# Will this change to a Trainium2 kernel pass its check?

The kernel runs 3 model parts in a row (ditxl, bertb, codegen350) on the 8 cores of one Trainium2 chip. It is written with Tile and Bass and kept as a source tree under src/, which a build step joins into one file. The check builds it, runs it in the instruction-level simulator with the race detector on, and compares the outputs with a reference. The source before the change passes.

## The change

~~~diff
--- a/src/bertb/layer.py
+++ b/src/bertb/layer.py
@@ -9,7 +9,6 @@
 PE = "S0 S1 S2 S3 T0 S4 T1 S5 T2 X0 T3 T4 T5 X1"
 DVE = "S0 S1 S2 T0 S3 T1 S4 T2 S5 T3 X0 T4 T5 X1"
 def run(c):
-    codegen.early_up(c)
     qkv.values_sp(c)
     loads.late(c)
     codegen.run(c)
--- a/src/codegen350/loads.py
+++ b/src/codegen350/loads.py
@@ -16,10 +16,9 @@
             src = past[first : first + n].rearrange("b h (p s) e -> p (b h) (s e)", s=4)
             dst = out[32 * j : 32 * j + 32, n * part : n * part + n].rearrange("p i h f -> p (i h) f")
             issue(c, AT[f"{name}{part}{j}"], dst, src)
-def early_down(c):
+def early(c):
     issue_parts(c, EARLY, "next_down", 2, c.a["cw_down"][:], c.x["codegen350_w_down"][:, :].rearrange("(k p) c -> p k c", p=128))
-def early_up(c):
-    c.sp.wait_ge(c.s.rx_rs2, PER_SEND)
+    c.sp.wait_ge(c.s.u_pe, 10)
     issue_parts(c, EARLY, "next_up", 2, c.a["cw_up"][:], c.x["codegen350_w_up"][:, :].rearrange("(k p) c -> p k c", p=128))
 def run(c):
     a, x, s = c.a, c.x, c.s
--- a/src/ditxl/layer.py
+++ b/src/ditxl/layer.py
@@ -8,14 +8,14 @@
 from src.ditxl.plan import BANKS
 AF = mybir.ActivationFunctionType
 SENDS = 7
-MLP_PE, MLP_DVE = "D0 D1 U0 D2 U1 W U2", "D0 D1 U0 D2 U1 U2"
+MLP_PE, MLP_DVE = "D0 D1 D2 D3 D4 U0 D5 U1 W U2", "D0 D1 D2 D3 D4 U0 D5 U1 U2"
 ATTN_PE = "N0 N1 R0 N2 N3 R1 N4 N5 R2 M S0 S1 S2 T0 S3 T1 S4 T2 S5 T3 S6 T4 S7 T5 S8 X0 T6 S9 T7 S10 T8 S11 T9 T10 T11 X1"
 ATTN_ACT = "N0 N1 N2 N3 N4 N5 E0 E1 E2 E3 T2 E4 E5 E6 T5 E7 E8 E9 T8 E10 E11 T11"
 ATTN_DVE = "R0 R1 R2 M S0 S1 S2 T0 S3 T1 S4 S5 T3 S6 T4 S7 S8 X0 T6 S9 T7 S10 S11 T9 T10 X1 N"
 def run(c):
     loads.first(c)
     bertb.early(c)
-    codegen350.early_down(c)
+    codegen350.early(c)
     pool(c)
     pe(c)
     act(c)
@@ -61,8 +61,8 @@
     proj.act(c)
     preload(c, AF.Gelu_apprx_tanh)
     mlp.up_act(c)
-    for i in range(3):
-        mlp.down_out(c, i, 1)
+    for n in range(6):
+        mlp.down_out(c, n, 1)
 def dve(c):
     mod.silu_dve(c)
     for n in range(2):
@@ -77,5 +77,5 @@
     steps(c, ATTN_DVE, table)
     gates.dve(c)
     proj.dve(c)
-    steps(c, MLP_DVE, {"D": lambda c, i: mlp.down_out(c, i, 0), "U": mlp.sum_dve})
+    steps(c, MLP_DVE, {"D": lambda c, n: mlp.down_out(c, n, 0), "U": mlp.sum_dve})
 
--- a/src/ditxl/mlp.py
+++ b/src/ditxl/mlp.py
@@ -42,26 +42,28 @@
         out = c.a["dhidT"][0 : HT[m], m, :].rearrange("p (c r t) -> p r c t", c=6, r=8)[:, 4 * half : 4 * half + 4]
         bias = c.a["cols"][0 : HT[m], COL_UP + m : COL_UP + m + 1]
         c.act.activation(out, ps, AF.Gelu_apprx_tanh, bias=bias).then_inc(c.s.u_act, 1)
-def down_pe(c, i):
-    if i == 0:
-        for n in (*names("w_down", 2), "w_down64"):
-            c.pe.wait_ge(*landed(c, AT[n]))
+def down_pe(c, n):
+    if n == 0:
+        for name in (*names("w_down", 2), "w_down64"):
+            c.pe.wait_ge(*landed(c, AT[name]))
         c.pe.wait_ge(c.s.u_act, 10)
         c.pe.wait_ge(c.s.d_pool, 2)
-    for q in range(6 * i, 6 * i + 6):
+    for q in range(3 * n, 3 * n + 3):
         if q >= 6:
             c.pe.wait_ge(c.s.d_act if q % 2 else c.s.d_dve, q // 2 - 2)
         for m in range(5):
             hid = c.a["dhidT"][:, m, 128 * (q % 6) : 128 * (q % 6) + 128]
-            last = c.pe.matmul(c.a.bank(DOWN[q % 6])[:, 0:CHUNK], hid, c.a["dw_down"][:, m, at(ORDER[i])], start=m == 0, stop=m == 4)
+            last = c.pe.matmul(c.a.bank(DOWN[q % 6])[:, 0:CHUNK], hid, c.a["dw_down"][:, m, at(ORDER[q // 6])], start=m == 0, stop=m == 4)
         last.then_inc(c.s.d_pe, 1)
-def down_out(c, i, odd):
-    if i == 2:
-        (c.act if odd else c.dve).wait_ge(c.s.tx_rs0, c.pool.remote_dma_broadcast_local_sem_inc)
-    for q in range(6 * i + odd, 6 * i + 6, 2):
-        (c.act if odd else c.dve).wait_ge(c.s.d_pe, q + 1)
-        out, ps = c.a["dsend"][:, i % 2, q % 6, :], c.a.bank(DOWN[q % 6])[:, 0:CHUNK]
-        (c.act.copy if odd else c.dve.tensor_copy)(out, ps).then_inc(c.s.d_act if odd else c.s.d_dve, 1)
+def down_out(c, n, odd):
+    engine = c.act if odd else c.dve
+    if n == 4:
+        engine.wait_ge(c.s.tx_rs0, c.pool.remote_dma_broadcast_local_sem_inc)
+    for q in range(3 * n, 3 * n + 3):
+        if q % 2 == odd:
+            engine.wait_ge(c.s.d_pe, q + 1)
+            out, ps = c.a["dsend"][:, q // 6 % 2, q % 6, :], c.a.bank(DOWN[q % 6])[:, 0:CHUNK]
+            (c.act.copy if odd else c.dve.tensor_copy)(out, ps).then_inc(c.s.d_act if odd else c.s.d_dve, 1)
 def down_send(c):
     for i, (rx, tx) in enumerate(((c.s.rx_rs0, c.s.tx_rs0), (c.s.rx_rs1, c.s.tx_rs1), (c.s.rx_rs2, c.s.tx_rs2))):
         if i == 2:
~~~

## Review

The change moves the next_up weight load of codegen350 earlier, into an early function guarded by u_pe at 10, and splits the down projection of ditxl into six steps. What does src/ditxl/layer.py issue on each engine, and in which order?

~~~text
$ cat -n src/ditxl/layer.py | sed -n '1,80p'
1	from src.common import consts
2	from concourse import mybir
3	from src.common.blocks import preload, warm
4	from src.common.order import steps
5	from src.bertb import loads as bertb
6	from src.codegen350 import loads as codegen350
7	from src.ditxl import attn, gates, ln1, loads, mlp, mod, proj, qkv
8	from src.ditxl.plan import BANKS
9	AF = mybir.ActivationFunctionType
10	SENDS = 7
11	MLP_PE, MLP_DVE = "D0 D1 U0 D2 U1 W U2", "D0 D1 U0 D2 U1 U2"
12	ATTN_PE = "N0 N1 R0 N2 N3 R1 N4 N5 R2 M S0 S1 S2 T0 S3 T1 S4 T2 S5 T3 S6 T4 S7 T5 S8 X0 T6 S9 T7 S10 T8 S11 T9 T10 T11 X1"
13	ATTN_ACT = "N0 N1 N2 N3 N4 N5 E0 E1 E2 E3 T2 E4 E5 E6 T5 E7 E8 E9 T8 E10 E11 T11"
14	ATTN_DVE = "R0 R1 R2 M S0 S1 S2 T0 S3 T1 S4 S5 T3 S6 T4 S7 S8 X0 T6 S9 T7 S10 S11 T9 T10 X1 N"
15	def run(c):
16	    loads.first(c)
17	    bertb.early(c)
18	    codegen350.early_down(c)
19	    pool(c)
20	    pe(c)
21	    act(c)
22	    dve(c)
23	def pool(c):
24	    consts.make(c)
25	    qkv.ones(c)
26	    ln1.tile_pool(c, 0)
27	    mod.first_send(c)
28	    for n in range(1, 6):
29	        ln1.tile_pool(c, n)
30	    qkv.value_pool(c)
31	    mod.second_send(c)
32	    attn.mix_send(c, 0)
33	    attn.mix_send(c, 1)
34	    mlp.pad(c)
35	    proj.pool_rstd(c)
36	    proj.send(c)
37	    mlp.residual(c)
38	    mlp.down_send(c)
39	    c.pool.wait_ge(c.s.tx, SENDS * c.pool.remote_dma_broadcast_local_sem_inc)
40	    for tx in (c.s.tx_rs1, c.s.tx_rs2):
41	        c.pool.wait_ge(tx, c.pool.remote_dma_broadcast_local_sem_inc)
42	def pe(c):
43	    mod.first_pe(c)
44	    mod.pack_pe(c)
45	    ln1.columns_pe(c)
46	    qkv.warm_pe(c)
47	    steps(c, ATTN_PE, {"N": qkv.rows_pe, "R": qkv.turn_pe, "S": attn.scores_pe, "T": attn.turn_pe, "M": mod.second_pe, "X": attn.mix_pe})
48	    warm(c, 8, c.a["dw_qkv"][:, 0, :, :].rearrange("p w e -> p (w e)"), BANKS["wait"])
49	    gates.pe(c)
50	    proj.pe(c)
51	    mlp.up_pe(c)
52	    steps(c, MLP_PE, {"D": mlp.down_pe, "U": mlp.sum_pe, "W": mlp.wait_pe})
53	def act(c):
54	    mod.silu_act(c)
55	    mod.first_act(c)
56	    for n in range(6):
57	        ln1.tile_act(c, n)
58	    ln1.columns_out(c, (2, 5, 8), True)
59	    steps(c, ATTN_ACT, {"N": qkv.rows_act, "E": attn.exp_act, "T": attn.turn_out})
60	    gates.act(c)
61	    proj.act(c)
62	    preload(c, AF.Gelu_apprx_tanh)
63	    mlp.up_act(c)
64	    for i in range(3):
65	        mlp.down_out(c, i, 1)
66	def dve(c):
67	    mod.silu_dve(c)
68	    for n in range(2):
69	        ln1.tile_dve(c, n)
70	    mod.pack_dve(c)
71	    for n in range(2, 6):
72	        ln1.tile_dve(c, n)
73	    mod.total(c, 0, 18, "dmod_all", c.s.rx_mod)
74	    ln1.columns_out(c, (0, 1, 3, 4, 6, 7), False)
75	    table = {"R": qkv.turn_dve, "S": attn.max_dve, "T": attn.turn_out, "M": mod.second_dve, "X": attn.mix_dve}
76	    table["N"] = lambda c: mod.total(c, 18, 54, "dmod_all2", c.s.rx_mod2)
77	    steps(c, ATTN_DVE, table)
78	    gates.dve(c)
79	    proj.dve(c)
80	    steps(c, MLP_DVE, {"D": lambda c, i: mlp.down_out(c, i, 0), "U": mlp.sum_dve})
~~~

ditxl issues engine by engine, with the sync-engine loads first; down_out on act is a loop of three, MLP_PE and MLP_DVE interleave D and U steps. What does src/ditxl/mlp.py show for the down steps, the sends and their waits?

~~~text
$ cat -n src/ditxl/mlp.py | sed -n '1,80p'
1	from concourse import mybir
2	from src.common import exchange
3	from src.common.arena import BF
4	from src.common.blocks import warm
5	from src.common.stream import landed, names
6	from src.ditxl.config import CHUNK, COL_UP, D, HT, KT, MY_T, T
7	from src.ditxl.loads import AT
8	from src.ditxl.plan import BANKS
9	ALU, AF = mybir.AluOpType, mybir.ActivationFunctionType
10	DOWN, SUM = BANKS["down"], BANKS["sum"]
11	ORDER = (2, 0, 1)
12	def at(n):
13	    return slice(CHUNK * n, CHUNK * n + CHUNK)
14	def up_pe(c):
15	    h2 = c.a["dh2_all"][:].rearrange("p r (k t) -> p r k t", k=KT)
16	    def product(n, k):
17	        m, half = divmod(n, 2)
18	        w = c.a["dw_up"][:, k, 128 * m : 128 * m + HT[m]]
19	        return c.pe.matmul(c.a.bank(BANKS["up"][n % 8])[0 : HT[m], 0:CHUNK], w, h2[:, 4 * half : 4 * half + 4, k, :], start=k == 0, stop=k == KT - 1)
20	    for n in names("w_up", 3):
21	        c.pe.wait_ge(*landed(c, AT[n]))
22	    c.pe.wait_ge(c.s.p_dve, 7)
23	    c.pe.wait_ge(c.s.p_act, 2)
24	    warm(c, 20, c.a["dw_up"][:, 0, 0:512], BANKS["wait"])
25	    for piece, rx in enumerate((c.s.rx_h2a, c.s.rx_h2b, c.s.rx_h2c)):
26	        c.pe.wait_ge(rx, exchange.PER_SEND)
27	        if piece < 2:
28	            for k in range(3 * piece, 3 * piece + 3):
29	                for n in range(8):
30	                    product(n, k)
31	    for n in range(10):
32	        if n >= 8:
33	            c.pe.wait_ge(c.s.u_act, n - 7)
34	        for k in range(6 if n < 8 else 0, KT):
35	            last = product(n, k)
36	        last.then_inc(c.s.u_pe, 1)
37	def up_act(c):
38	    for n in range(10):
39	        m, half = divmod(n, 2)
40	        c.act.wait_ge(c.s.u_pe, n + 1)
41	        ps = c.a.bank(BANKS["up"][n % 8])[0 : HT[m], 0:CHUNK].rearrange("p (r c t) -> p r c t", r=4, c=6)
42	        out = c.a["dhidT"][0 : HT[m], m, :].rearrange("p (c r t) -> p r c t", c=6, r=8)[:, 4 * half : 4 * half + 4]
43	        bias = c.a["cols"][0 : HT[m], COL_UP + m : COL_UP + m + 1]
44	        c.act.activation(out, ps, AF.Gelu_apprx_tanh, bias=bias).then_inc(c.s.u_act, 1)
45	def down_pe(c, i):
46	    if i == 0:
47	        for n in (*names("w_down", 2), "w_down64"):
48	            c.pe.wait_ge(*landed(c, AT[n]))
49	        c.pe.wait_ge(c.s.u_act, 10)
50	        c.pe.wait_ge(c.s.d_pool, 2)
51	    for q in range(6 * i, 6 * i + 6):
52	        if q >= 6:
53	            c.pe.wait_ge(c.s.d_act if q % 2 else c.s.d_dve, q // 2 - 2)
54	        for m in range(5):
55	            hid = c.a["dhidT"][:, m, 128 * (q % 6) : 128 * (q % 6) + 128]
56	            last = c.pe.matmul(c.a.bank(DOWN[q % 6])[:, 0:CHUNK], hid, c.a["dw_down"][:, m, at(ORDER[i])], start=m == 0, stop=m == 4)
57	        last.then_inc(c.s.d_pe, 1)
58	def down_out(c, i, odd):
59	    if i == 2:
60	        (c.act if odd else c.dve).wait_ge(c.s.tx_rs0, c.pool.remote_dma_broadcast_local_sem_inc)
61	    for q in range(6 * i + odd, 6 * i + 6, 2):
62	        (c.act if odd else c.dve).wait_ge(c.s.d_pe, q + 1)
63	        out, ps = c.a["dsend"][:, i % 2, q % 6, :], c.a.bank(DOWN[q % 6])[:, 0:CHUNK]
64	        (c.act.copy if odd else c.dve.tensor_copy)(out, ps).then_inc(c.s.d_act if odd else c.s.d_dve, 1)
65	def down_send(c):
66	    for i, (rx, tx) in enumerate(((c.s.rx_rs0, c.s.tx_rs0), (c.s.rx_rs1, c.s.tx_rs1), (c.s.rx_rs2, c.s.tx_rs2))):
67	        if i == 2:
68	            c.pool.wait_ge(c.s.f_pe, 1)
69	            exchange.credit(c, c.s.rx_credit)
70	        c.pool.wait_ge(c.s.d_dve, 3 * i + 3)
71	        c.pool.wait_ge(c.s.d_act, 3 * i + 3)
72	        if i == 2:
73	            c.pool.wait_ge(c.s.rx_credit, exchange.CREDITS)
74	        exchange.send(c, c.a["drecv"][:, :, i % 2, :], c.a["dsend"][:, i % 2], rx, tx, rearrange="R (S p) t f -> S (p t) R f")
75	def pad(c):
76	    c.pool.drain()
77	    c.pool.memset(c.a["dw_down"][64:128, 4, :], 0.0).then_inc(c.s.d_pool, 1)
78	    c.pool.wait_ge(c.s.v_pe, 4)
79	    c.pool.memset(c.a["dhidT"][64:128, 4, :], 0.0).then_inc(c.s.d_pool, 1)
80	    c.pool.drain()
~~~

down_pe waits for d_act or d_dve before reusing a DOWN bank, and down_send waits for f_pe before its third send. Where do residual, sum_pe, wait_pe and sum_dve stand, and what does each wait for?

~~~text
$ cat -n src/ditxl/mlp.py | sed -n '81,140p'
81	def residual(c):
82	    c.pool.wait_ge(*landed(c, AT["bd"]))
83	    c.pool.wait_ge(c.s.p_dve, 5)
84	    c.pool.wait_ge(c.s.g_act, 6)
85	    c.pool.tensor_tensor(c.a["dgate2"][:], c.a["dgate5"][:], c.a["dbd"][:], ALU.mult)
86	    c.pool.drain()
87	    c.pool.tensor_tensor(c.a["dx1"][:], c.a["dx1"][:], c.a["dgate2"][:], ALU.add).then_inc(c.s.f_pool, 1)
88	def wait_pe(c):
89	    c.pe.wait_ge(c.s.d_dve, 9)
90	    c.pe.wait_ge(c.s.d_act, 9)
91	    warm(c, 14, c.a["dw_down"][:, 0, 0:512], bank=DOWN[0])
92	def sum_pe(c, i):
93	    if i == 2:
94	        c.pe.wait_ge(c.s.f_dve, 1)
95	    c.pe.wait_ge((c.s.rx_rs0, c.s.rx_rs1, c.s.rx_rs2)[i], exchange.PER_SEND)
96	    for r in range(8):
97	        last = c.pe.matmul(c.a.bank(SUM[i])[0:MY_T, 0:CHUNK], c.a["id_b"][0:MY_T, 0:MY_T], c.a["drecv"][:, r, i % 2, :], start=r == 0, stop=r == 7)
98	    last.then_inc(c.s.f_pe, 1)
99	def sum_dve(c, i):
100	    if i == 0:
101	        c.dve.wait_ge(c.s.f_pool, 1)
102	    c.dve.wait_ge(c.s.f_pe, i + 1)
103	    cols = at(ORDER[i])
104	    c.dve.tensor_tensor(c.a["dtmp"][:], c.a.bank(SUM[i])[0:MY_T, 0:CHUNK], c.a["dgate5"][:, cols], ALU.mult)
105	    c.dve.drain()
106	    c.dve.tensor_tensor(c.a["dy"][:, cols], c.a["dtmp"][:], c.a["dx1"][:, cols], ALU.add).then_inc(c.s.f_dve, 1)
107	    c.dve.drain()
108	def y_all(c):
109	    return c.a.dram("dy_dram", (T, D), BF)
110	def y_send(c):
111	    c.pool.wait_ge(c.s.f_dve, 3)
112	    exchange.gather_rows(c, y_all(c)[:, :], c.a["dy"][:], c.s.rx_y)
~~~

The change shifts next_up from bertb into the early function of codegen350. Which parts and semaphores do its loads use, and what else is in src/codegen350/loads.py?

~~~text
$ cat -n src/codegen350/loads.py | sed -n '1,70p'
1	from src.bertb.mlp import y_all
2	from src.common.exchange import PER_SEND, PER_SHARED
3	from src.common.stream import issue, issue_parts
4	from src.bertb.loads import AT as EARLY, LOADS as BEFORE
5	from src.codegen350.config import B, I, J, PARTS
6	def blocks(name):
7	    return [f"{name}{part}{j}" for part in range(PARTS) for j in range(J)]
8	NAMES = ["cos", "sin", "wq", "wk", "wv", *blocks("k"), "bd", *blocks("v"), "o0", "o1"]
9	AT = {n: BEFORE + i for i, n in enumerate(NAMES)}
10	LOADS = BEFORE + len(NAMES)
11	def cache(c, name, out, past):
12	    n = I // PARTS
13	    for part in range(PARTS):
14	        for j in range(J):
15	            first = I * j + n * part
16	            src = past[first : first + n].rearrange("b h (p s) e -> p (b h) (s e)", s=4)
17	            dst = out[32 * j : 32 * j + 32, n * part : n * part + n].rearrange("p i h f -> p (i h) f")
18	            issue(c, AT[f"{name}{part}{j}"], dst, src)
19	def early_down(c):
20	    issue_parts(c, EARLY, "next_down", 2, c.a["cw_down"][:], c.x["codegen350_w_down"][:, :].rearrange("(k p) c -> p k c", p=128))
21	def early_up(c):
22	    c.sp.wait_ge(c.s.rx_rs2, PER_SEND)
23	    issue_parts(c, EARLY, "next_up", 2, c.a["cw_up"][:], c.x["codegen350_w_up"][:, :].rearrange("(k p) c -> p k c", p=128))
24	def run(c):
25	    a, x, s = c.a, c.x, c.s
26	    c.sp.wait_ge(s.bp_pe, 3)
27	    for n in ("cos", "sin"):
28	        issue(c, AT[n], a[f"c{n}"][:], x[f"codegen350_{n}"][0, :].partition_broadcast(128))
29	    for i, n in enumerate("qkv"):
30	        issue(c, AT[f"w{n}"], a["cw"][:, i, :, :], x[f"codegen350_w_{n}"][:, :].rearrange("(k p) c -> p k c", p=128))
31	    cache(c, "k", a["ck"], x["codegen350_k_past"])
32	    issue(c, AT["bd"], a["cbd"][:], x["codegen350_b_down"][:].partition_broadcast(B))
33	def late(c):
34	    c.sp.wait_ge(c.s.rx_x3, PER_SEND)
35	    c.sp.wait_ge(c.s.bd_pe, 1)
36	    cache(c, "v", c.a["cv"], c.x["codegen350_v_past"])
37	    for i in (0, 1):
38	        src = c.x["codegen350_w_o"][:, :].rearrange("(h e) c -> e h c", h=2)
39	        issue(c, AT[f"o{i}"], c.a["cw_o"][64 * i : 64 * i + 64, :, :], src)
40	def rows(c):
41	    c.sp.wait_ge(c.s.rx_y1, PER_SHARED)
42	    c.sp.dma_start(out=c.a["crows"][:], in_=y_all(c)[288:384, :]).then_inc(c.s.cx_in, 16)
~~~

issue_parts fills cw_up and the wait becomes the local u_pe count rather than rx_rs2; mlp.py uses DOWN and SUM banks side by side. Hazards: bytes under cw_up, DOWN and SUM bank sharing, load numbering, a blocked sync queue, and drecv or dsend reuse. Where are cw_up and the neighbouring tiles placed?

~~~text
$ grep -rnE 'cw_up|cw_down|dhidT|dsend|drecv|dh2_all|dw_up|dw_down|dgate5|dx1"|"dy"|dtmp|arena\.|dbd' src
src/ditxl/gates.py:4:GATES = ((18, "dgate2"), (45, "dgate5"))
src/ditxl/proj.py:67:        v.tensor_tensor(a["dtmp"][:], a.bank(BANKS["proj"][n])[0:MY_T, 0:CHUNK], a["dgate2"][:, at(n)], ALU.mult)
src/ditxl/proj.py:69:        v.tensor_tensor(a["dx1"][:, at(n)], a["dtmp"][:], a["dx_own"][:, at(n)], ALU.add)
src/ditxl/proj.py:71:        v.bn_stats(st[:, 6 * n : 6 * n + 6], a["dx1"][:, at(n)])
src/ditxl/proj.py:76:        norms.shift_scale(c.nc, a["dxn2"][:, at(n)], a["dx1"][:, at(n)], mv[:, 0:1], a["drstd"][0:MY_T, 0:1]).then_inc(s.p_dve, 1)
src/ditxl/proj.py:88:        exchange.gather(c, c.a["dh2_all"][:, :, at], c.a["dh2T"][:, at], rx)
src/ditxl/mlp.py:15:    h2 = c.a["dh2_all"][:].rearrange("p r (k t) -> p r k t", k=KT)
src/ditxl/mlp.py:18:        w = c.a["dw_up"][:, k, 128 * m : 128 * m + HT[m]]
src/ditxl/mlp.py:24:    warm(c, 20, c.a["dw_up"][:, 0, 0:512], BANKS["wait"])
src/ditxl/mlp.py:42:        out = c.a["dhidT"][0 : HT[m], m, :].rearrange("p (c r t) -> p r c t", c=6, r=8)[:, 4 * half : 4 * half + 4]
src/ditxl/mlp.py:55:            hid = c.a["dhidT"][:, m, 128 * (q % 6) : 128 * (q % 6) + 128]
src/ditxl/mlp.py:56:            last = c.pe.matmul(c.a.bank(DOWN[q % 6])[:, 0:CHUNK], hid, c.a["dw_down"][:, m, at(ORDER[i])], start=m == 0, stop=m == 4)
src/ditxl/mlp.py:63:        out, ps = c.a["dsend"][:, i % 2, q % 6, :], c.a.bank(DOWN[q % 6])[:, 0:CHUNK]
src/ditxl/mlp.py:74:        exchange.send(c, c.a["drecv"][:, :, i % 2, :], c.a["dsend"][:, i % 2], rx, tx, rearrange="R (S p) t f -> S (p t) R f")
src/ditxl/mlp.py:77:    c.pool.memset(c.a["dw_down"][64:128, 4, :], 0.0).then_inc(c.s.d_pool, 1)
src/ditxl/mlp.py:79:    c.pool.memset(c.a["dhidT"][64:128, 4, :], 0.0).then_inc(c.s.d_pool, 1)
src/ditxl/mlp.py:85:    c.pool.tensor_tensor(c.a["dgate2"][:], c.a["dgate5"][:], c.a["dbd"][:], ALU.mult)
src/ditxl/mlp.py:87:    c.pool.tensor_tensor(c.a["dx1"][:], c.a["dx1"][:], c.a["dgate2"][:], ALU.add).then_inc(c.s.f_pool, 1)
src/ditxl/mlp.py:91:    warm(c, 14, c.a["dw_down"][:, 0, 0:512], bank=DOWN[0])
src/ditxl/mlp.py:97:        last = c.pe.matmul(c.a.bank(SUM[i])[0:MY_T, 0:CHUNK], c.a["id_b"][0:MY_T, 0:MY_T], c.a["drecv"][:, r, i % 2, :], start=r == 0, stop=r == 7)
src/ditxl/mlp.py:104:    c.dve.tensor_tensor(c.a["dtmp"][:], c.a.bank(SUM[i])[0:MY_T, 0:CHUNK], c.a["dgate5"][:, cols], ALU.mult)
src/ditxl/mlp.py:106:    c.dve.tensor_tensor(c.a["dy"][:, cols], c.a["dtmp"][:], c.a["dx1"][:, cols], ALU.add).then_inc(c.s.f_dve, 1)
src/ditxl/mlp.py:112:    exchange.gather_rows(c, y_all(c)[:, :], c.a["dy"][:], c.s.rx_y)
src/ditxl/plan.py:7:    "r4": [[("dw_o", (128, KT, D), BF)], [("drecv", (MY_T, 8, 2, CHUNK), BF)]],
src/ditxl/plan.py:8:    "r5": [[("dw_up", (128, KT, HID), BF), ("dw_down", (128, 5, D), BF)]],
src/ditxl/plan.py:11:        [("dh2_all", (128, 8, KT * MY_T), BF), ("dhidT", (128, 5, T), BF), ("dsend", (128, 2, 6, CHUNK), BF)],
src/ditxl/plan.py:13:    "kt": [[("dgate2", (MY_T, D), F32), ("dgate5", (MY_T, D), F32), ("dx1", (MY_T, D), F32)]],
src/ditxl/plan.py:15:        ("dy", (MY_T, D), BF),
src/ditxl/plan.py:19:        ("dnmax", (128, 12), F32), ("drinv", (MY_T, 16), F32), ("dbv", (128, MY_E), BF), ("dtmp", (MY_T, CHUNK), F32),
src/ditxl/plan.py:20:        ("dx_own", (MY_T, D), BF), ("dbo", (1, D), BF), ("dbd", (MY_T, D), BF),
src/ditxl/loads.py:48:    load("bd", a["dbd"][:], x["ditxl_b_down"][:].partition_broadcast(MY_T))
src/ditxl/loads.py:49:    issue_parts(c, AT, "w_up", 3, a["dw_up"][:], x["ditxl_w_up"][:, :].rearrange("(k p) c -> p k c", p=128))
src/ditxl/loads.py:51:    issue_parts(c, AT, "w_down", 2, a["dw_down"][:, 0:4, :], wd[0:512, :].rearrange("(k p) c -> p k c", p=128))
src/ditxl/loads.py:52:    load("w_down64", a["dw_down"][0:64, 4, :], wd[512:576, :])
src/bertb/qkv.py:18:    x = a["dy"][0:MY_T, 0:D]
src/bertb/qkv.py:75:    g.tensor_tensor(a["bx1"][:], a["dy"][0:MY_T, 0:D], a["bbo"][:], ALU.add).then_inc(s.b_pool, 1)
src/codegen350/mlp.py:19:    by_tiles(c.nc, outs, lambda m, k: c.a["cw_up"][:, k, 128 * m : 128 * m + 128], lambda m, k: c.a["chT"][:, k, :], KT).then_inc(c.s.cu_pe, 1)
src/codegen350/mlp.py:38:            c.pe.matmul(c.a.bank(PARTS[n])[0:B, :], c.a["chidT"][:, m, :], c.a["cw_down"][:, m, at(n)], start=m == 0, stop=False)
src/codegen350/plan.py:12:        ("dit_parts", (128, 2048), BF), ("cw_down", (128, HM, D), BF),
src/codegen350/plan.py:14:    "r5": [[("cw_up", (128, KT, 512), BF), ("cw_o", (128, 2, D), BF)]],
(42 lines in all)
~~~

cw_up, dw_up and dw_down lie in r5 of the plans. Which tiles of ditxl share r5, and which banks do DOWN, SUM, wait and up take?

~~~text
$ cat -n src/ditxl/plan.py | sed -n '1,50p'
1	from src.common.arena import BF, F32
2	from src.ditxl.config import CHUNK, D, E, HID, KT, MY_E, MY_T, T
3	PLAN = {
4	    "r1": [[("dw_mod", (128, 6 * D), BF), ("dw_mod16", (16, 6 * D), BF)]],
5	    "r2": [[("dx", (128, 6, D), BF), ("dhT", (128, KT, T), BF)]],
6	    "r3": [[("dw_qkv", (128, KT, 3, MY_E), BF)]],
7	    "r4": [[("dw_o", (128, KT, D), BF)], [("drecv", (MY_T, 8, 2, CHUNK), BF)]],
8	    "r5": [[("dw_up", (128, KT, HID), BF), ("dw_down", (128, 5, D), BF)]],
9	    "r6": [
10	        [("dqk_rows", (128, 6, 2 * MY_E), BF), ("dqk", (72, 2, 2, T), BF), ("dv", (128, 6, 2, E + 1), BF), ("dpT", (128, 2, 6, T), BF), ("dp", (128, 4, T), BF)],
11	        [("dh2_all", (128, 8, KT * MY_T), BF), ("dhidT", (128, 5, T), BF), ("dsend", (128, 2, 6, CHUNK), BF)],
12	    ],
13	    "kt": [[("dgate2", (MY_T, D), F32), ("dgate5", (MY_T, D), F32), ("dx1", (MY_T, D), F32)]],
14	    "act": [[
15	        ("dy", (MY_T, D), BF),
16	        ("dcond", (128, 2), BF), ("dtanh", (128, 2), F32), ("dsilu", (128, 2), BF),
17	        ("dmod_part", (128, 54), F32), ("dmod_all", (128, 8, 18), F32), ("dmod_all2", (128, 8, 36), F32), ("dmod", (128, 54), F32), ("dmod_b", (128, 54), BF),
18	        ("dst", (128, 6, 18), F32), ("dmv", (128, 6, 2), F32), ("drstd", (128, 6), F32), ("dnb", (128, 6), F32),
19	        ("dnmax", (128, 12), F32), ("drinv", (MY_T, 16), F32), ("dbv", (128, MY_E), BF), ("dtmp", (MY_T, CHUNK), F32),
20	        ("dx_own", (MY_T, D), BF), ("dbo", (1, D), BF), ("dbd", (MY_T, D), BF),
21	        ("dxn2", (MY_T, D), BF), ("dmix", (MY_T, 8, MY_E), BF), ("dmix_all", (MY_T, 8, MY_E), BF),
22	        ("dmixT", (128, KT * MY_T), BF), ("dh2T", (128, KT * MY_T), BF),
23	    ]],
24	}
25	BANKS = {
26	    "mod": 0, "pack": 1, "columns": (2, 3, 4, 5, 6, 7),
27	    "rows": (6, 7), "turned_rows": (4, 5), "mod2": 7, "scores": (0, 2, 4), "turned": (6, 7), "mix": (0, 2), "gates": (6, 7, 0),
28	    "mixT": (4, 5), "proj": (1, 2, 3), "pieces": (6, 7, 4),
29	    "up": (0, 1, 2, 3, 4, 5, 6, 7), "down": (4, 5, 6, 7, 0, 1), "sum": (2, 3, 2),
30	    "wait": 0,
31	}
~~~

PSUM: ditxl down takes banks 4,5,6,7,0,1 and sum takes 2,3,2, so those two lists share no bank. Plan r5 puts cw_up at the start, where dw_up starts. Where does src name r5 and the regions, and what are KT and HID of ditxl?

~~~text
$ grep -rnE '"r5"|"r4"|REGIONS|class Arena|def bank|class .*:|KT =|KT,|HID =|HID,|^D =|^D,|CHUNK =|MY_T =|^T,|^T =|HM' src
src/ditxl/proj.py:5:from src.ditxl.config import CHUNK, EPS, KT, MY_T
src/ditxl/config.py:1:T, D, HEADS, E = 768, 1152, 16, 72
src/ditxl/config.py:4:KT = D // 128
src/ditxl/config.py:7:MY_T = T // 8
src/ditxl/config.py:9:HID = 4608 // 8
src/ditxl/config.py:11:CHUNK = 384
src/ditxl/mlp.py:6:from src.ditxl.config import CHUNK, COL_UP, D, HT, KT, MY_T, T
src/ditxl/plan.py:2:from src.ditxl.config import CHUNK, D, E, HID, KT, MY_E, MY_T, T
src/ditxl/plan.py:5:    "r2": [[("dx", (128, 6, D), BF), ("dhT", (128, KT, T), BF)]],
src/ditxl/plan.py:6:    "r3": [[("dw_qkv", (128, KT, 3, MY_E), BF)]],
src/ditxl/plan.py:7:    "r4": [[("dw_o", (128, KT, D), BF)], [("drecv", (MY_T, 8, 2, CHUNK), BF)]],
src/ditxl/plan.py:8:    "r5": [[("dw_up", (128, KT, HID), BF), ("dw_down", (128, 5, D), BF)]],
src/ditxl/qkv.py:4:from src.ditxl.config import COL_K, COL_Q, E, KT, MY_E, SCALE
src/common/arena.py:6:SIZES = {"const": 8192, "r1": 36864, "r2": 27648, "r3": 9216, "r4": 20736, "r5": 21888, "r6": 36864, "act": 30720, "kt": 20480}
src/common/arena.py:7:REGIONS, _at = {}, FIRST
src/common/arena.py:9:    REGIONS[_name] = (_at, _bytes)
src/common/arena.py:11:class Arena:
src/common/arena.py:16:                base, size = REGIONS[region]
src/common/arena.py:41:    def bank(self, i, n=1):
src/common/arena.py:43:    def bank16(self, i, n=1):
src/common/order.py:20:class Sems:
src/common/order.py:26:class Ctx:
src/build.py:43:class Module:
src/bertb/proj.py:5:from src.bertb.config import CHUNK, COL_BA, COL_GA, EPS, KT, MY_T
src/bertb/config.py:1:T, D, HEADS, E = 384, 768, 12, 64
src/bertb/config.py:4:KT = D // 128
src/bertb/config.py:5:MY_T = T // 8
src/bertb/config.py:6:CHUNK = 384
src/bertb/config.py:7:HM = 3072 // 128
src/bertb/mlp.py:7:from src.bertb.config import D, EPS, HM, KT, MY_T, T
src/bertb/mlp.py:40:    lhsTs = [c.a["bhidT"][:, MY_T * m : MY_T * m + MY_T] for m in range(HM)]
src/bertb/mlp.py:41:    proj.two_chunks(c, lhsTs, [c.a["bw_down"][:, m, :] for m in range(HM)], OUT).then_inc(c.s.bd_pe, 1)
src/bertb/attn.py:4:from src.bertb.config import E, KT, MY_T
src/bertb/plan.py:2:from src.bertb.config import D, E, HEADS, HM, KT, MY_T
src/bertb/plan.py:5:    "r1": [[("bw_up", (128, KT, HM * 128), BF)]],
src/bertb/plan.py:6:    "r2": [[("bw_qkv", (128, 3, KT, D), BF)]],
src/bertb/plan.py:7:    "r3": [[("bw_o", (128, KT, D), BF)]],
src/bertb/plan.py:8:    "r4": [[("bxT3_all", (128, 8, KT * MY_T), BF)]],
src/bertb/plan.py:9:    "r6": [[("bw_down", (128, HM, D), BF)]],
src/bertb/plan.py:16:        ("bxT", (128, KT * MY_T), BF), ("bqT", (128, KT, 64), BF), ("bkT", (128, KT * MY_T), BF), ("bv", (MY_T, HEADS, E + 1), BF),
(57 lines in all)
~~~

bertb's bw_down sits in r6 under dhidT and dsend. issue_parts and landed come from src/common/stream. How does a load number choose its semaphore, and can the new order on the sync engine let a wait be met by another load?

~~~text
$ cat -n src/common/stream.py | sed -n '1,60p'
1	def landed(c, i):
2	    return c.ring[i % len(c.ring)], 16 * (i // len(c.ring) + 1)
3	def issue(c, i, out, src):
4	    r = len(c.ring)
5	    if i >= r:
6	        c.sp.wait_ge(c.ring[i % r], 16 * (i // r))
7	    c.sp.dma_start(out=out, in_=src).then_inc(c.ring[i % r], 16)
8	def names(name, n):
9	    return [f"{name}.{i}" for i in range(n)]
10	def issue_parts(c, at, name, n, out, src):
11	    step = out.shape[1] // n
12	    for i, part in enumerate(names(name, n)):
13	        cols = slice(step * i, step * i + step)
14	        issue(c, at[part], out[:, cols], src[:, cols])
~~~

The first loads of ditxl and of bertb, and codegen350's next_down loads, stand ahead of the new u_pe wait on the sync engine. What does src/bertb/loads.py issue, with which waits?

~~~text
$ cat -n src/bertb/loads.py | sed -n '1,60p'
1	from src.common.exchange import PER_SEND
2	from src.common.stream import issue, issue_parts, names
3	from src.bertb.config import MY_T
4	from src.bertb.plan import VECTORS
5	from src.ditxl.loads import LOADS as BEFORE
6	PARTS = {"up": 6, "q": 2, "k": 2, "v": 2, "o": 2, "down": 6, "next_down": 2, "next_up": 2}
7	NAMES = [n for w in ("up", "q", "k", "v", "o", *VECTORS, "next_down", "next_up", "down") for n in (names(w, PARTS[w]) if w in PARTS else [w])]
8	AT = {n: BEFORE + i for i, n in enumerate(NAMES)}
9	LOADS = BEFORE + len(NAMES)
10	KEYS = dict(zip(VECTORS, ("b_v", "b_o", "g_a", "b_a", "b_down", "g_m", "b_m")))
11	def early(c):
12	    w = {n: c.x[f"bertb_w_{n}"][:, :].rearrange("(k p) c -> p k c", p=128) for n in ("q", "k", "v", "o", "up")}
13	    c.sp.wait_ge(c.s.n_pe, 6)
14	    c.sp.wait_ge(c.s.m_pe, 3)
15	    issue_parts(c, AT, "up", PARTS["up"], c.a["bw_up"][:], w["up"])
16	    c.sp.wait_ge(c.s.rx_mix, 2 * PER_SEND)
17	    for i, n in enumerate("qkv"):
18	        if n == "v":
19	            c.sp.wait_ge(c.s.rx_h2c, PER_SEND)
20	        issue_parts(c, AT, n, PARTS[n], c.a["bw_qkv"][:, i, :, :], w[n])
21	    issue_parts(c, AT, "o", PARTS["o"], c.a["bw_o"][:], w["o"])
22	    c.sp.wait_ge(c.s.tx, 7 * c.pool.remote_dma_broadcast_local_sem_inc)
23	    for n in VECTORS:
24	        issue(c, AT[n], c.a[n][:], c.x[f"bertb_{KEYS[n]}"][:].partition_broadcast(MY_T))
25	def late(c):
26	    src = c.x["bertb_w_down"][:, :].rearrange("(m p r) c -> p m r c", p=128, r=4)
27	    for m, n in enumerate(names("down", PARTS["down"])):
28	        issue(c, AT[n], c.a["bw_down"][:, 4 * m : 4 * m + 4, :], src[:, m])
29	def parts(weight):
30	    return [AT[n] for n in names(weight, PARTS[weight])]
~~~

The run of bertb drops early_up, which held the sync engine until rx_rs2; qkv.values_sp followed the removed wait. What does src/bertb/qkv.py do on the sync engine, and which waits guard its first reads?

~~~text
$ cat -n src/bertb/qkv.py | sed -n '1,80p'
1	from concourse import mybir
2	from src.common import exchange
3	from src.common.arena import BF
4	from src.common.blocks import by_tiles, transposes
5	from src.common.stream import landed
6	from src.bertb.config import CHUNK, COL_K, COL_Q, D, E, HEADS, KT, MY_T, SCALE
7	from src.bertb.loads import AT, parts
8	from src.bertb.plan import BANKS
9	ALU = mybir.AluOpType
10	def columns(c, first, n):
11	    return c.a["cols"][:, first : first + n].unsqueeze(2).to_broadcast([128, n, MY_T])
12	def tiles(ap):
13	    return ap.rearrange("p (m t) -> p m t", t=MY_T)
14	def v_all(c, n):
15	    return c.a.dram(f"bv_dram{n}", (8 * MY_T, 6 * (E + 1)), BF)
16	def pe(c):
17	    a, s, pe = c.a, c.s, c.pe
18	    x = a["dy"][0:MY_T, 0:D]
19	    for half in (0, 1):
20	        pe.wait_ge(s.f_dve, 2 + half)
21	        ps = a.bank16(BANKS["x"])[:, 3 * MY_T * half : 3 * MY_T * half + 3 * MY_T]
22	        last = transposes(c.nc, ps, [x[:, 128 * k : 128 * k + 128] for k in range(3 * half, 3 * half + 3)], a["id_b"])
23	    last.then_inc(s.bq_pe, 1)
24	    xT = [a["bxT"][:, MY_T * k : MY_T * k + MY_T] for k in range(KT)]
25	    w = a["bw_qkv"]
26	    def turned(which, bank):
27	        outs = [a.bank(bank)[:, MY_T * m : MY_T * m + MY_T] for m in range(KT)]
28	        by_tiles(c.nc, outs, lambda m, k: w[:, which, k, 128 * m : 128 * m + 128], lambda m, k: xT[k], KT).then_inc(s.bq_pe, 1)
29	    for i in parts("k"):
30	        pe.wait_ge(*landed(c, i))
31	    pe.wait_ge(s.bq_dve, 1)
32	    turned(1, BANKS["keys"])
33	    for i in parts("v"):
34	        pe.wait_ge(*landed(c, i))
35	    for n in (0, 1):
36	        for k in range(KT):
37	            last = pe.matmul(a.bank(BANKS["values"][n])[0:MY_T, 0:CHUNK], xT[k], w[:, 2, k, CHUNK * n : CHUNK * n + CHUNK], start=k == 0, stop=k == KT - 1)
38	        last.then_inc(s.bq_pe, 1)
39	    for i in parts("q"):
40	        pe.wait_ge(*landed(c, i))
41	    turned(0, BANKS["queries"])
42	def dve(c):
43	    a, s, v = c.a, c.s, c.dve
44	    v.wait_ge(s.bq_pe, 1)
45	    v.tensor_copy(a["bxT"][:], a.bank16(BANKS["x"])[:, 0 : KT * MY_T]).then_inc(s.bq_dve, 1)
46	    v.wait_ge(s.bq_pe, 2)
47	    v.tensor_tensor(tiles(a["bkT"][:]), tiles(a.bank(BANKS["keys"])[:, 0 : KT * MY_T]), columns(c, COL_K, KT), ALU.add).then_inc(s.bq_dve, 1)
48	    v.wait_ge(*landed(c, AT["bbv"]))
49	    for n in (0, 1):
50	        v.wait_ge(s.bq_pe, 3 + n)
51	        at = slice(CHUNK * n, CHUNK * n + CHUNK)
52	        ps, bias = (t.rearrange("p (h e) -> p h e", e=E) for t in (a.bank(BANKS["values"][n])[0:MY_T, 0:CHUNK], a["bbv"][:, at]))
53	        v.tensor_tensor(a["bv"][:, 6 * n : 6 * n + 6, 0:E], ps, bias, ALU.add).then_inc(s.bq_dve, 1)
54	    v.wait_ge(s.bq_pe, 5)
55	    v.wait_ge(s.b_pool, 1)
56	    v.scalar_tensor_tensor(a["bqT"][:, :, 0:MY_T], tiles(a.bank(BANKS["queries"])[:, 0 : KT * MY_T]), SCALE, columns(c, COL_Q, KT), op0=ALU.mult, op1=ALU.add).then_inc(s.bq_dve, 1)
57	def pool(c):
58	    a, s, g = c.a, c.s, c.pool
59	    g.memset(a["bqT"][:], 0.0)
60	    g.memset(a["bv"][:, :, E : E + 1], 1.0).then_inc(s.b_pool, 1)
61	    g.wait_ge(s.f_dve, 3)
62	    exchange.credit(c, s.rx_free)
63	    g.wait_ge(s.bq_dve, 2)
64	    g.wait_ge(s.rx_free, exchange.CREDITS)
65	    exchange.gather(c, a["bkT_all"][:], a["bkT"][:], s.rx_k)
66	    g.wait_ge(s.b_pool, 1)
67	    for n, rx in enumerate((s.rx_v0, s.rx_v1)):
68	        g.wait_ge(s.bq_dve, 3 + n)
69	        exchange.gather_rows(c, v_all(c, n)[:, :], a["bv"][:, 6 * n : 6 * n + 6].rearrange("p h e -> p (h e)"), rx)
70	def residual(c):
71	    a, g, s = c.a, c.pool, c.s
72	    for n in ("bbo", "bga", "bba", "bbd"):
73	        g.wait_ge(*landed(c, AT[n]))
74	    g.tensor_tensor(a["bt"][:], a["bba"][:], a["bbd"][:], ALU.add)
75	    g.tensor_tensor(a["bx1"][:], a["dy"][0:MY_T, 0:D], a["bbo"][:], ALU.add).then_inc(s.b_pool, 1)
76	def values_sp(c):
77	    c.sp.wait_ge(c.s.rx_k, exchange.PER_SEND)
78	    for n, (rx, bv_in) in enumerate(((c.s.rx_v0, c.s.bv_in0), (c.s.rx_v1, c.s.bv_in1))):
79	        c.sp.wait_ge(rx, exchange.PER_SHARED)
80	        src = v_all(c, n)[:, :].rearrange("(s p) (h e) -> p s h e", p=128, h=6)
~~~

The ditxl loads stand ahead of bertb on the sync engine. What does src/ditxl/loads.py issue and wait for, and how many loads are numbered before bertb?

~~~text
$ cat -n src/ditxl/loads.py | sed -n '1,70p'
1	from concourse import bass
2	from src.common.stream import issue, issue_parts, names
3	from src.ditxl.config import D, HALF, MY_T
4	ROWS = ["b_mod", "up", "up64", "bq", "bk", "bga", "bba", "bbq", "bbk", "cg", "cb", "cup"]
5	NAMES = ["x3", "cond", "cond16", "mod", "mod16", "x4", *ROWS, "x5", "x0", "x1", "x2", "wq", "wk", "wv", "mod_b", "mod16_b", "bv", "bup"]
6	NAMES += [*names("wo", 3), "own1", "own0", "bo", "bd", *names("w_up", 3), *names("w_down", 2), "w_down64"]
7	AT = {n: i for i, n in enumerate(NAMES)}
8	LOADS = len(NAMES)
9	def first(c):
10	    a, x = c.a, c.x
11	    def load(name, out, src):
12	        issue(c, AT[name], out, src)
13	    def tile(i):
14	        load(f"x{i}", a["dx"][:, i, :], x["ditxl_x"][128 * i : 128 * i + 128, :])
15	    cond, w, rows = x["ditxl_cond"], x["ditxl_w_mod"], a["rows"]
16	    tile(3)
17	    load("cond", a["dcond"][:, 0:1], cond[0:1, 0:128].rearrange("o p -> p o"))
18	    load("cond16", a["dcond"][0:16, 1:2], cond[0:1, 128:144].rearrange("o p -> p o"))
19	    load("mod", a["dw_mod"][:, : 2 * D], w[0:128, : 2 * D])
20	    load("mod16", a["dw_mod16"][:, : 2 * D], w[128:144, : 2 * D])
21	    def vector(name, key, at, n, p):
22	        load(name, rows[at : at + n, 0:p], x[key].rearrange("(n p) -> n p", p=p))
23	    tile(4)
24	    c.sp.wait_ge(c.s.const, 1)
25	    vector("b_mod", "ditxl_b_mod", 0, 54, 128)
26	    load("up", rows[54:58, :], x["ditxl_b_up"][0:512].rearrange("(n p) -> n p", p=128))
27	    load("up64", rows[58:59, 0:64], x["ditxl_b_up"][512:576].rearrange("(n p) -> n p", p=64))
28	    vector("bq", "ditxl_b_q", 59, 2, 72)
29	    vector("bk", "ditxl_b_k", 61, 2, 72)
30	    for name, key, at, n in (
31	        ("bga", "bertb_g_a", 63, 6), ("bba", "bertb_b_a", 69, 6), ("bbq", "bertb_b_q", 75, 6), ("bbk", "bertb_b_k", 81, 6),
32	        ("cg", "codegen350_g_a", 87, 8), ("cb", "codegen350_b_a", 95, 8), ("cup", "codegen350_b_up", 103, 4),
33	    ):
34	        vector(name, key, at, n, 128)
35	    for i in (5, 0, 1, 2):
36	        tile(i)
37	    for n in "qkv":
38	        load(f"w{n}", a["dw_qkv"][:, :, "qkv".index(n), :], x[f"ditxl_w_{n}"][:, :].rearrange("(k p) c -> p k c", p=128))
39	    load("mod_b", a["dw_mod"][:, 2 * D :], w[0:128, 2 * D :])
40	    load("mod16_b", a["dw_mod16"][:, 2 * D :], w[128:144, 2 * D :])
41	    load("bv", a["dbv"][:], x["ditxl_b_v"][:].partition_broadcast(128))
42	    load("bup", a["bup_cols"][:].rearrange("p (m r) -> p m r", r=4), x["bertb_b_up"].rearrange("(m p r) -> p m r", p=128, r=4))
43	    issue_parts(c, AT, "wo", 3, a["dw_o"][:], x["ditxl_w_o"][:, :].rearrange("(k p) c -> p k c", p=128))
44	    pid = c.sp.partition_id()
45	    load("own1", a["dx_own"][0:48, :], x["ditxl_x"][bass.ds(pid * 48 + HALF, 48), :])
46	    load("own0", a["dx_own"][48:96, :], x["ditxl_x"][bass.ds(pid * 48, 48), :])
47	    load("bo", a["dbo"][:], x["ditxl_b_o"][:].partition_broadcast(1))
48	    load("bd", a["dbd"][:], x["ditxl_b_down"][:].partition_broadcast(MY_T))
49	    issue_parts(c, AT, "w_up", 3, a["dw_up"][:], x["ditxl_w_up"][:, :].rearrange("(k p) c -> p k c", p=128))
50	    wd = x["ditxl_w_down"]
51	    issue_parts(c, AT, "w_down", 2, a["dw_down"][:, 0:4, :], wd[0:512, :].rearrange("(k p) c -> p k c", p=128))
52	    load("w_down64", a["dw_down"][0:64, 4, :], wd[512:576, :])
~~~

Load numbers: 42 ditxl loads, next_up at 65 and 66 share ring 17 and 18 with loads 41 and 42; PE waits for 41 in D0, after u_pe 10. The size of cw_up rests on KT of codegen350, still unread. What does src/codegen350/config.py give for D, KT and HM?

~~~text
$ grep -rnE . src/codegen350/config.py
1:B, D, HEADS, E = 96, 1024, 16, 64
2:HALF = 48
3:J, I = 4, 24
4:PARTS = 4
5:PAST = 128
6:SCALE = 0.125
7:EPS = 1e-5
8:KT = D // 128
9:XT = 6
10:HM = 4
11:GROUPS = 2 * I
12:TURNED = 2 * GROUPS
13:COL_G, COL_B, COL_UP = 87, 95, 103
14:CORES = ("core_a", "core_b", "hbm")
15:SHARD = {
16:    "codegen350_w_q": (None, CORES),
17:    "codegen350_w_k": (None, CORES),
18:    "codegen350_w_v": (None, CORES),
19:    "codegen350_k_past": (None, CORES, None, None),
20:    "codegen350_v_past": (None, CORES, None, None),
21:    "codegen350_w_o": (CORES, None),
22:    "codegen350_w_up": (None, CORES),
23:    "codegen350_b_up": (CORES,),
24:    "codegen350_w_down": (CORES, None),
25:}
~~~

cw_up is 8*512*2 = 8192 bytes (KT = 1024//128), below dw_up's 9*576*2 = 10368, so it lies in dw_up alone. The first ditxl and bertb loads stand ahead of the u_pe wait; next on the sync engine comes values_sp. The detector's rule for shared ring semaphores was not read and stays open. Does the changed kernel pass the check, or does ring 17 raise a semaphore race?

## Verdict

1. The change loads cw_up after u_pe 10 instead of rx_rs2, and cuts the down steps in halves, with D4 before U0 and D5 after it.
2. Bytes: cw_up is 8*512*2 = 8192, inside dw_up's 9*576*2 = 10368 (r5). The readers of dw_up, ditxl/mlp.py 18 and 24, precede the tenth u_pe increment (line 36) on PE. Closed.
3. Banks: down 4,5,6,7,0,1 and sum 2,3,2 are disjoint; D0 waits for u_act 10. For q of 6 or more, PE waits for q//2-2 copies of that parity, which includes q-6. Closed.
4. dsend: n == 4 starts at q = 12, so both engines wait for tx_rs0 before slot 0 is reused. drecv: the third send still waits for f_pe 1 and the credits. Closed.
5. Deadlock: U0 needs rx_rs0, from sends after D1; D4 copies need tx_rs0; W needs D5 copies, which follow U0 on DVE. No cycle. On the sync engine, values_sp comes next and waits for rx_k, which follows f_dve 3.
6. bw_down (r6) lost rx_rs2, but rx_k follows the pool's tx_rs1 and tx_rs2 waits. Closed.
7. Weightiest: next_up.0 is load 65, on ring 17 with w_down64 (41), which PE awaits after u_pe 10. Line 6 of stream.py waits for 32 before load 65 is issued, so load 41 alone can meet PE's wait. The detector's rule was not read, so that stays open, but likely harmless.

Forecast: passes.

## The check

~~~text
tile_stack_ditxl_bertb_codegen350.py: 37 modules, 1745 lines
Relative error of output 0 in the simulator: 2.542e-03
Relative error of output 1 in the simulator: 4.536e-03
Relative error of output 2 in the simulator: 6.053e-03
1 passed
~~~

## What the pass rests on

The changed kernel passes, so ring 17 raised nothing in that run. The wait most likely carrying the safety is u_pe at 10 ahead of the cw_up loads, since cw_up lies in dw_up's bytes. How do the changed lines of src/codegen350/loads.py read now?

~~~text
$ cat -n src/codegen350/loads.py | sed -n '16,28p'
16	            src = past[first : first + n].rearrange("b h (p s) e -> p (b h) (s e)", s=4)
17	            dst = out[32 * j : 32 * j + 32, n * part : n * part + n].rearrange("p i h f -> p (i h) f")
18	            issue(c, AT[f"{name}{part}{j}"], dst, src)
19	def early(c):
20	    issue_parts(c, EARLY, "next_down", 2, c.a["cw_down"][:], c.x["codegen350_w_down"][:, :].rearrange("(k p) c -> p k c", p=128))
21	    c.sp.wait_ge(c.s.u_pe, 10)
22	    issue_parts(c, EARLY, "next_up", 2, c.a["cw_up"][:], c.x["codegen350_w_up"][:, :].rearrange("(k p) c -> p k c", p=128))
23	def run(c):
24	    a, x, s = c.a, c.x, c.s
25	    c.sp.wait_ge(s.bp_pe, 3)
26	    for n in ("cos", "sin"):
27	        issue(c, AT[n], a[f"c{n}"][:], x[f"codegen350_{n}"][0, :].partition_broadcast(128))
28	    for i, n in enumerate("qkv"):
~~~

Line 21 of src/codegen350/loads.py holds the u_pe wait, right before the cw_up loads of line 22. Both cw_up and dw_up start at the base of r5, and 8192 bytes of it are shared. Does the run fail on those bytes once line 21 is taken away, and with which message?

The wait for u_pe 10 keeps the two cw_up loads off the bytes of dw_up until PE has finished the up products of src/ditxl/mlp.py lines 15 to 36. Without it the sync engine goes on after its wait for seven sends (src/bertb/loads.py line 22), which does not wait for the up products, and writes the first 8192 bytes of r5 while the products still read dw_up. The race detector should then report a data race between a DMA write of cw_up and a matmul read of dw_up; the check on the last writing tensor could speak first.

~~~diff
--- a/src/codegen350/loads.py
+++ b/src/codegen350/loads.py
@@ -18,7 +18,6 @@
             issue(c, AT[f"{name}{part}{j}"], dst, src)
 def early(c):
     issue_parts(c, EARLY, "next_down", 2, c.a["cw_down"][:], c.x["codegen350_w_down"][:, :].rearrange("(k p) c -> p k c", p=128))
-    c.sp.wait_ge(c.s.u_pe, 10)
     issue_parts(c, EARLY, "next_up", 2, c.a["cw_up"][:], c.x["codegen350_w_up"][:, :].rearrange("(k p) c -> p k c", p=128))
 def run(c):
     a, x, s = c.a, c.x, c.s
~~~

The run should fail with a RaceCondition on the r5 bytes, between a sync-engine DMA writing cw_up and a PE matmul reading dw_up; less likely, with a message that dw_up is potentially conflicting with cw_up.

~~~text
tile_stack_ditxl_bertb_codegen350.py: 37 modules, 1744 lines
E   concourse.bass_interp.WorkerRaceCondition: Worker process crashed during simulation: 1 (exit code 1), 2 (exit code 1), 3 (exit code 1), 4 (exit code 1), 5 (exit code 1), 6 (exit code 1), 7 (exit code 1), 8 (exit code 1)
E   Worker 1 raised bass_rust.RaceCondition: Single-core race (core 0)
E   WRITE(timed_kernel/cw_up_235) without proper synchronization with prior op READ(timed_kernel/dw_up_159) which is PE instruction #530, but this WRITE is only synchronized with PE instructions through #510. The current op is SDMA packets on HWDGE queue of SP (qSPDynamicHW) engines 0,1,2,3,4,5,6,7,8,9,10,11,12,13,14,15 (#65 on engine 0).
E   Prior Instruction I-1018 :  PE Matmult out=[dt.float32@psum_set:[[4096, 128], [1, 512]]] in=[dt.bfloat16@timed_kernel/dw_up_159_set:[[5184, 128], [1, 512]], dt.bfloat16@timed_kernel/id_b_243_set:[[128, 128], [1, 128]]] start_tensor_calc=True stop_tensor_calc=True tile_size=(128, 128) tile_position=(0, 0)  layer=timed_kernel
E   Current Instruction I-237 :  SP DMACopy wait:S[k_load17]>=32 out=[dt.bfloat16@timed_kernel/cw_up_235_set:[[4096, 128], [512, 4], [1, 512]]] in=[dt.bfloat16@codegen350_w_up_set:[[512, 128], [65536, 4], [1, 512]]] queue=qSPDynamicHW mode=Copy oob_is_err=True cce_op=AluOpType.bypass single_packet=False ant_dge_precooked=True  update:S[k_load17]+=16 layer=timed_kernel
E   Prior READ AP: PhysicalAccessPattern(ap=[[5184, 128], [1, 512]], offset=0, dtype=dt.bfloat16, dynamic_ap_info=None, memref='timed_kernel/dw_up_159', memsetref='timed_kernel/dw_up_159_set', shape_register=None, bass_ap=None)
E   Current WRITE AP: PhysicalAccessPattern(ap=[[4096, 128], [512, 4], [1, 512]], offset=0, dtype=dt.bfloat16, dynamic_ap_info=None, memref='timed_kernel/cw_up_235', memsetref='timed_kernel/cw_up_235_set', shape_register=None, bass_ap=None)
E   Shadow view of prior READ:1052
E   Shadow view of current WRITE:1168
E   Prior Instruction Traceback:
E     File "test_sim_stack_ditxl_bertb_codegen350.py", line 1161, in test_tile_stack_ditxl_bertb_codegen350
E       _rtest()
E     File "test_sim_stack_ditxl_bertb_codegen350.py", line 867, in test_tile_stack_ditxl_bertb_codegen350
E       _ret = tile_stack_ditxl_bertb_codegen350_kernel(tc, ins, outs)
E     File "src/main.py:7, in tile_stack_ditxl_bertb_codegen350_kernel
E       schedule__program(tc, ins, outs)
E     File "src/schedule.py:16, in schedule__program
E       ditxl_layer__run(c)
E     File "src/ditxl/layer.py:20, in ditxl_layer__run
E       ditxl_layer__pe(c)
E     File "src/ditxl/layer.py:51, in ditxl_layer__pe
E       ditxl_mlp__up_pe(c)
E     File "src/ditxl/mlp.py:24, in ditxl_mlp__up_pe
E       common_blocks__warm(c, 20, c.a["dw_up"][:, 0, 0:512], ditxl_plan__BANKS["wait"])
E     File "src/common/blocks.py:16, in common_blocks__warm
E       c.pe.matmul(c.a.bank(bank)[:, 0 : rhs.shape[-1]], c.a["id_b"][:], rhs, start=True, stop=True)
E   Current Instruction Traceback:
E     File "test_sim_stack_ditxl_bertb_codegen350.py", line 1161, in test_tile_stack_ditxl_bertb_codegen350
E       _rtest()
E     File "test_sim_stack_ditxl_bertb_codegen350.py", line 867, in test_tile_stack_ditxl_bertb_codegen350
E       _ret = tile_stack_ditxl_bertb_codegen350_kernel(tc, ins, outs)
E     File "src/main.py:7, in tile_stack_ditxl_bertb_codegen350_kernel
E       schedule__program(tc, ins, outs)
E     File "src/schedule.py:16, in schedule__program
E       ditxl_layer__run(c)
E     File "src/ditxl/layer.py:18, in ditxl_layer__run
E       codegen350_loads__early(c)
E     File "src/codegen350/loads.py:21, in codegen350_loads__early
E       common_stream__issue_parts(c, bertb_loads__AT, "next_up", 2, c.a["cw_up"][:], c.x["codegen350_w_up"][:, :].rearrange("(k p) c -> p k c", p=128))
E     File "src/common/stream.py:14, in common_stream__issue_parts
...
E     File "src/common/stream.py:7, in common_stream__issue
E       c.sp.dma_start(out=out, in_=src).then_inc(c.ring[i % r], 16)
E   caused by RuntimeError: in instruction I-237: OpDebugInfo(OpDebugInfoData { op_name: None, tensorizer_id: None, filename: Some("tile_stack_ditxl_bertb_codegen350.py"), lineno: Some(334), bass_funcname: Some("common_stream__issue"), kernel_name: Some("test_tile_stack_ditxl_bertb_codegen350:timed_kernel"), 
E   (The other workers' errors are in this exception's `raised`, and on stderr.)
1 failed
~~~

## Why

The cw_up loads of src/codegen350/loads.py overwrite bytes of dw_up: each tile stands first in r5 of its plan. The changed kernel holds these loads behind u_pe 10; src/ditxl/mlp.py line 36 gives the tenth increment with the last up product, after PE's other reads of dw_up (lines 18 and 24). It passed. With only that wait removed, worker 1 raised RaceCondition: the cw_up write was not synchronized with a warm matmul of line 24, PE instruction #530, but with PE only through #510. The runs do not isolate the count 10, the halved down steps or the ring semaphore that load 65 shares.

Here the cw_up loads over dw_up passed behind rx_rs2 before the change and behind u_pe 10 after it, and raced once the u_pe wait was removed.

Read before the verdict: src/ditxl/layer.py:1-80, src/ditxl/mlp.py:1-80, src/ditxl/mlp.py:81-140, src/codegen350/loads.py:1-70, src/ditxl/plan.py:1-50, src/common/stream.py:1-60, src/bertb/loads.py:1-60, src/bertb/qkv.py:1-80, src/ditxl/loads.py:1-70.
